# Will this change to a Trainium2 kernel pass its check?

The kernel runs 3 model parts in a row (ast, sdxl, stablelm) on the 8 cores of one Trainium2 chip. It is written with Tile and Bass and kept as a source tree under src/, which a build step joins into one file. The check builds it, runs it in the instruction-level simulator with the race detector on, and compares the outputs with a reference. The source before the change passes.

## The change

~~~diff
--- a/src/ast/attention.py
+++ b/src/ast/attention.py
@@ -20,6 +20,7 @@
             here = slice(at, at + size)
             ahead.added(at, size, s.do("dve", env.nc.vector.tensor_copy, x[:, here], env.tile("a.xin")[:, here]))
         ahead.end()
+        heads.prepare(s)
 def gather(env, i):
     Gathered(env, f"a{i}.1", cfg.COLS, cfg.GATHER_WAVES).send()
 def attend(env, i, cols):
--- a/src/ast/layer.py
+++ b/src/ast/layer.py
@@ -1,5 +1,5 @@
 from src.ast import attention, config as cfg, mlp, weights
-from src.common import consts, heads, publish
+from src.common import consts, publish
 def loads(env):
     parts = (("wqkv", weights.qkv), ("wof", weights.out), ("wup", weights.up), ("wdown", weights.down))
     return [(f"a{i}.{name}", lambda i=i, make=make: make(env, i)) for i in range(cfg.LAYERS) for name, make in parts]
@@ -23,5 +23,4 @@
     consts.load(env)
     cols.load_first()
     attention.first(env, cols)
-    heads.prepare(env)
 
--- a/src/common/heads.py
+++ b/src/common/heads.py
@@ -14,12 +14,12 @@
         Buffer("v", [PART, TOKENS // PART, SLOTS, PART], BF16, first, last),
         *(Buffer(f"vt{i}", [PART, TOKENS], BF16, first, last) for i in (0, 1)),
     ]
-def prepare(env):
-    memset = env.nc.vector.memset
-    memset(env.tile("k")[HEAD:], 0.0)
-    memset(env.tile("k")[HEAD : HEAD + 1], 1.0)
-    memset(env.tile("v")[:, :, :, HEAD:], 1.0)
-    memset(env.tile("q")[HEAD:], 0.0)
+def prepare(s):
+    tile, memset = s.env.tile, s.env.nc.vector.memset
+    zero = s.do("dve", memset, tile("k")[HEAD:], 0.0)
+    s.do("dve", memset, tile("k")[HEAD : HEAD + 1], 1.0, needs=(zero,))
+    s.do("dve", memset, tile("q")[HEAD:], 0.0)
+    s.do("dve", memset, tile("v")[:, :, :, HEAD:], 1.0)
 def clear_maxima(env):
     env.nc.vector.memset(env.tile("q")[HEAD : HEAD + 1], 0.0)
 class PairSplit:
--- a/src/schedule.py
+++ b/src/schedule.py
@@ -1,6 +1,6 @@
 STAGES = (
     ["setup", "a0.norm", "a.vectors", "a0.qkv", "a0.attn", "s.vectors", "l.vectors", "a0.out", "a0.mnorm", "a0.up", "a0.down", "s.columns", "a0.sum"]
-    + ["a1.norm", "s.memory", "a1.qkv", "a1.attn", "a1.out", "a1.mnorm", "a1.up", "a1.down", "l.tables", "a1.sum"]
+    + ["a1.norm", "s.memory", "a1.qkv", "a1.attn", "a1.out", "a1.mnorm", "a1.up", "a1.down", "l.tables", "s.heads", "a1.sum"]
     + ["s.norm", "s.qkv", "s.attn", "s.out", "a.publish", "s.cross", "s.cout", "s.mnorm", "s.up", "s.down", "s.sum"]
     + ["l.norm", "s.publish", "l.qkv", "l.attn", "l.out", "l.end"]
 )
--- a/src/sdxl/config.py
+++ b/src/sdxl/config.py
@@ -12,7 +12,8 @@
 EPS = "eps5"
 PAIR, ALL = ("core_a", "core_b"), ("core_a", "core_b", "hbm")
 SHARDING = {
-    **{f"sdxl_w_{n}": (None, PAIR) for n in ("q", "k", "v", "ck", "cv")},
+    **{f"sdxl_w_{n}": (None, PAIR) for n in ("q", "k", "v")},
+    **{f"sdxl_w_{n}": (None, ALL) for n in ("ck", "cv")},
     "sdxl_w_gate": (None, ALL),
     "sdxl_b_gate": (ALL,),
     "sdxl_w_up": (None, ALL),
--- a/src/sdxl/cross.py
+++ b/src/sdxl/cross.py
@@ -5,15 +5,12 @@
 from src.common.heads import HIGH, LOW, SCALE
 from src.common.softmax import exponential, negated_max
 from src.sdxl import config as cfg, mlp
-from src.sdxl.memory import place
 PAIRS = cfg.WIDTH // PART
 PER = 5
 def key(env, head):
-    core, slot = place(head)
-    return env.tile("s.cks")[:, core, slot, :]
+    return env.tile("s.ck")[:, head % 2, head // 2, :]
 def value(env, head):
-    core, slot = place(head)
-    return env.tile("s.cvs")[:, core, slot, :]
+    return env.tile("s.cv")[:, head, :]
 def follow(env, cols):
     columns = env.tile("s.ch")
     return Follow(env, env.tile("s.x")[:], env.tile("s.cn")[:], "work1", cfg.EPS, lambda k: columns[:, k, :], cfg.COLS // 2, lambda k: cols.col("g_c", k), lambda k: cols.col("b_c", k))
--- a/src/sdxl/layer.py
+++ b/src/sdxl/layer.py
@@ -14,6 +14,7 @@
         "s.vectors": lambda: cols.load(),
         "s.columns": lambda: cols.turn(),
         "s.memory": lambda: memory.make(env),
+        "s.heads": lambda: memory.spread(env),
         "s.norm": lambda: (attention.gather(env), enter(env, env.tile("y0"))),
         "s.qkv": lambda: attention.attend(env),
         "s.attn": lambda: attention.send(env),
--- a/src/sdxl/memory.py
+++ b/src/sdxl/memory.py
@@ -1,30 +1,30 @@
-from src.common.heads import HIGH, LOW
 from src.common.matmul import accumulate
-from src.common.project import weights_first
-from src.common.shapes import BF16, F32, HEAD, PART
+from src.common.shapes import BF16, CORES, F32, HEAD, PART
 from src.sdxl import config as cfg
+EACH = cfg.WIDTH // CORES
 def make(env):
-    nc, raw, mem, weight = env.nc, env.tile("s.memr"), env.tile("s.mem"), env.tile("s.wckv")
+    nc, raw, mem, weight, mine = env.nc, env.tile("s.memr"), env.tile("s.mem"), env.tile("s.wckv"), env.tile("s.kv")
     for first in range(0, cfg.MEM_COLS, 8):
         turned = env.arena.psum("one", [PART, 8, PART], BF16)
         for j in range(8):
             nc.tensor.transpose(turned[:, j, :], raw[:, (first + j) * PART : (first + j + 1) * PART], env.tile("ident")[:])
         nc.vector.tensor_copy(mem[:, first : first + 8, :], turned[:])
-    k, v = env.tile("s.ck"), env.tile("s.cv")
+    out = env.arena.psum("one", [PART, 512], F32)
+    accumulate(env, out[:, : 2 * EACH], [(mem[:, j, :], weight[:, j, :]) for j in range(cfg.MEM_COLS)])
+    nc.vector.tensor_copy(mine[:], out[:, : 2 * EACH])
+    flat = "p r c -> p (r c)"
+    keys, values = (env.tile(name)[:].rearrange(flat).rearrange("p (r c) -> p r c", r=CORES) for name in ("s.keys", "s.values"))
+    env.exchange.gather([(keys, mine[:, :EACH]), (values, mine[:, EACH:])])
+def spread(env):
+    nc, keys, values, k, v = env.nc, env.tile("s.keys"), env.tile("s.values"), env.tile("s.ck"), env.tile("s.cv")
     nc.vector.memset(k[HEAD : HEAD + 1], 1.0)
     nc.vector.memset(v[:, :, HEAD:], 1.0)
-    for cols, places in ((slice(0, PART), ((LOW, 0), (HIGH, 1))), (slice(PART, cfg.MINE), ((LOW, 2),))):
-        out = weights_first(env, weight, cols, cfg.MEM_COLS, lambda k, _: mem[:, k, :], 1, cfg.MEM)
-        for rows, slot in places:
-            nc.vector.tensor_copy(k[:HEAD, slot, :], out.piece(0, rows))
-    out = env.arena.psum("one", [PART, 512], F32)
-    vals = slice(cfg.MINE, 2 * cfg.MINE)
-    accumulate(env, out[:, : cfg.MINE], [(mem[:, j, :], weight[:, j, vals]) for j in range(cfg.MEM_COLS)])
-    nc.vector.tensor_copy(v[:, :, :HEAD], out[:, : cfg.MINE].rearrange("p (n e) -> p n e", e=HEAD))
-    flat = "p n e -> p (n e)", "p r n e -> p r (n e)"
-    keys, vals = env.tile("s.cks"), env.tile("s.cvs")
-    env.exchange.gather([(keys[:].rearrange(flat[1]), k[:].rearrange(flat[0])), (vals[:].rearrange(flat[1]), v[:].rearrange(flat[0]))])
-def place(head):
-    pair, i = divmod(head, 5)
-    return (2 * pair, i) if i < 3 else (2 * pair + 1, i - 3)
+    flat = keys[:].rearrange("p r c -> p (r c)")
+    for first in range(0, cfg.COLS, 5):
+        turned = env.arena.psum("one", [PART, 8, PART], BF16)
+        for j in range(5):
+            nc.tensor.transpose(turned[:, j, :], flat[:, (first + j) * PART : (first + j + 1) * PART], env.tile("ident")[:])
+        nc.vector.tensor_copy(k[:HEAD, 0, first : first + 5, :], turned[:HEAD, :5, :])
+        nc.vector.tensor_copy(k[:HEAD, 1, first : first + 5, :], turned[HEAD:, :5, :])
+    nc.vector.tensor_copy(v[:, :, :HEAD], values[:].rearrange("p r c -> p (r c)").rearrange("p (n e) -> p n e", e=HEAD))
 
--- a/src/sdxl/plan.py
+++ b/src/sdxl/plan.py
@@ -5,16 +5,17 @@
 from src.sdxl import config as cfg
 COLUMNS = 6 * cfg.COLS + 2 * cfg.HIDDEN
 WAVES = (4, 3, 2, 1)
-SLOTS = cfg.WHOLE + 1
 def memory():
+    each = cfg.WIDTH // CORES
     return [
-        Buffer("s.wckv", [PART, cfg.MEM_COLS, 2 * cfg.MINE], BF16, "a0.up", "s.memory"),
+        Buffer("s.wckv", [PART, cfg.MEM_COLS, 2 * each], BF16, "a0.up", "s.memory"),
         Buffer("s.memr", [PART, cfg.MEM_COLS * PART], BF16, "a0.up", "s.memory"),
         Buffer("s.mem", [PART, cfg.MEM_COLS, PART], BF16, "s.memory", "s.memory"),
-        Buffer("s.ck", [HEAD + 1, SLOTS, cfg.MEM], BF16, "s.memory", "a1.qkv"),
-        Buffer("s.cv", [PART, SLOTS, HEAD + 1], BF16, "s.memory", "a1.qkv"),
-        Buffer("s.cks", [HEAD + 1, CORES, SLOTS, cfg.MEM], BF16, "s.memory", "s.cross"),
-        Buffer("s.cvs", [PART, CORES, SLOTS, HEAD + 1], BF16, "s.memory", "s.cross"),
+        Buffer("s.kv", [PART, 2 * each], BF16, "s.memory", "a1.qkv"),
+        Buffer("s.keys", [PART, CORES, each], BF16, "a0.up", "s.heads"),
+        Buffer("s.values", [PART, CORES, each], BF16, "a0.up", "s.heads"),
+        Buffer("s.ck", [HEAD + 1, 2, cfg.COLS, cfg.MEM], BF16, "s.heads", "s.cross"),
+        Buffer("s.cv", [PART, 2 * cfg.COLS, HEAD + 1], BF16, "s.heads", "s.cross"),
     ]
 def cross():
     pairs = cfg.WIDTH // PART
--- a/src/sdxl/weights.py
+++ b/src/sdxl/weights.py
@@ -1,6 +1,6 @@
 from src.common.columns import Columns
 from src.common.heads import PairSplit
-from src.common.shapes import HEAD, PART
+from src.common.shapes import CORES, HEAD, PART
 from src.sdxl import config as cfg
 from src.sdxl.plan import COLUMNS
 BY_BLOCK = "(k p) c -> p k c"
@@ -15,8 +15,9 @@
     tile = env.tile("s.wqkv")
     return two(env, tile, "k", 0, 256) + two(env, tile, "q", 128, 320) + two(env, tile, "v", 384, 512)
 def cross_memory(env):
-    tile = env.tile("s.wckv")
-    return [(env.tile("s.memr")[:], env.ins["sdxl_mem"][:, :])] + two(env, tile, "ck", 0, 128) + two(env, tile, "cv", 192, 320)
+    tile, each = env.tile("s.wckv"), cfg.WIDTH // CORES
+    halves = [(tile[:, :, i * each : (i + 1) * each], env.ins[f"sdxl_w_{n}"].rearrange(BY_BLOCK, p=PART)) for i, n in enumerate(("ck", "cv"))]
+    return [(env.tile("s.memr")[:], env.ins["sdxl_mem"][:, :]), *halves]
 def out(env):
     size = cfg.WHOLE * HEAD
     view = env.ins["sdxl_w_o"].rearrange("(j r) c -> r j c", r=2 * size + HEAD)
--- a/src/stablelm/attention.py
+++ b/src/stablelm/attention.py
@@ -25,7 +25,7 @@
         s.warm(banks.flat(0), cfg.WARM)
         work = Projection(s, banks, cols, Gathered(env, "l", cfg.COLS, cfg.GATHER_WAVES))
         heads = Heads(s, banks, work.ready, outs)
-        work.run([lambda i=i: heads.scores(i) for i in range(cfg.HEADS)])
+        work.run([lambda i=i: heads.scores(i) for i in (0, 1)])
         heads.run()
 def send(env):
     env.exchange.gather([(env.tile(f"l.mall{j}")[:], env.tile(f"l.m{j}")[:]) for j in range(BLOCKS)])
--- a/src/stablelm/causal.py
+++ b/src/stablelm/causal.py
@@ -66,14 +66,14 @@
     def run(self):
         n = len(self.outs)
         self.turn(0)
-        self.turn(1)
         for i in range(n):
             self.weigh(i)
+            if i:
+                self.divide(i - 1)
             if i + 2 < n:
-                self.turn(i + 2)
-            if i:
-                self.sum(i - 1)
-                self.divide(i - 1)
-        self.sum(n - 1)
+                self.scores(i + 2)
+            if i + 1 < n:
+                self.turn(i + 1)
+            self.sum(i)
         self.divide(n - 1)
 
--- a/src/stablelm/plan.py
+++ b/src/stablelm/plan.py
@@ -18,8 +18,8 @@
         Buffer("l.mask", [PART, 2, PART], BF16, "l.tables", "l.qkv"),
         Buffer("l.odd.raw", [SHARD, WINDOW + PART], F32, "l.vectors", "l.tables"),
         Buffer("l.odd", [SHARD, WINDOW + PART], BF16, "l.tables", "l.out"),
-        Buffer("l.cos", [PART, cfg.TOKENS], F32, "l.tables", "l.qkv"),
-        Buffer("l.sin", [PART, cfg.TOKENS], F32, "l.tables", "l.qkv"),
+        Buffer("l.cos", [PART, cfg.TOKENS], BF16, "l.tables", "l.qkv"),
+        Buffer("l.sin", [PART, cfg.TOKENS], BF16, "l.tables", "l.qkv"),
     ]
 def buffers():
     return [
@@ -31,7 +31,7 @@
         Buffer("l.wqkv", [PART, cfg.COLS, 3 * cfg.MINE], BF16, "s.up", "l.qkv"),
         Buffer("l.wo", [PART, cfg.COLS, cfg.MINE], BF16, "s.up", "l.out"),
         *(Buffer(f"l.flat{i}", [PART, cfg.TOKENS], BF16, "l.qkv", "l.qkv") for i in range(4)),
-        *(Buffer(f"l.{n}{i}", [PART, cfg.TOKENS], F32, "l.qkv", "l.qkv") for i in range(4) for n in ("straight", "crossed")),
+        *(Buffer(f"l.{n}{i}", [PART, cfg.TOKENS], BF16, "l.qkv", "l.qkv") for i in range(4) for n in ("straight", "crossed")),
         Buffer("l.qbias", [PART, 2], F32, "l.tables", "l.qkv"),
         *(Buffer(f"l.m{i}", [PART, cfg.TOKENS], BF16, "l.qkv", "l.out") for i in range(cfg.MINE // PART)),
         *(Buffer(f"l.mall{i}", [PART, CORES, cfg.TOKENS], BF16, "l.attn", "l.out") for i in range(cfg.MINE // PART)),
--- a/src/stablelm/project.py
+++ b/src/stablelm/project.py
@@ -15,7 +15,7 @@
         for part in most:
             for bank in range(len(ORDER)):
                 self.product(bank, part, part is most[0], False)
-        later = {4: [scores[0]], 5: [scores[1]], 6: scores[2:]}
+        later = {4: [scores[0]], 5: [scores[1]], 6: []}
         for bank, (kind, j) in enumerate(ORDER):
             made = self.product(bank, final, False, True)
             follow = self.values(j, bank, made) if kind == "v" else self.rotate(kind, j, bank, made)
@@ -35,16 +35,16 @@
         bias, scale = (self.cols.col("b_k", j), 1.0) if kind == "k" else (env.tile("l.qbias")[:, j : j + 1], SCALE)
         out = s.do("act", nc.scalar.activation, flat[:], self.banks.flat(bank)[:, :n], ACT.Identity, bias=bias, scale=scale, needs=(made,))
         self.banks.release(bank, 1, out)
-        along = s.do("pool", nc.gpsimd.tensor_tensor, out=straight[:], in0=flat[:], in1=env.tile("l.cos")[:], op=ALU.mult, needs=(out,))
+        along = s.do("dve", nc.vector.tensor_tensor, out=straight[:], in0=flat[:], in1=env.tile("l.cos")[:], op=ALU.mult, needs=(out,))
         def follow():
             other = 6 + bank % 2
             swapped = s.matmul(self.banks.flat(other)[:, :n], env.tile("l.rotate")[:], flat[:], needs=(out, *self.banks.needs(other)), mark=True)
             cross = s.do("dve", nc.vector.tensor_tensor, out=crossed[:], in0=self.banks.flat(other)[:, :n], in1=env.tile("l.sin")[:], op=ALU.mult, needs=(swapped,))
             self.banks.release(other, 1, cross)
-            for i, (engine, queue) in enumerate((("dve", nc.vector), ("pool", nc.gpsimd))):
+            for i in (0, 1):
                 rows, slot = slice(i * HEAD, (i + 1) * HEAD), 2 * j + i
-                token = s.do(engine, queue.tensor_tensor, out=env.tile(kind)[:HEAD, slot, :n], in0=straight[rows, :], in1=crossed[rows, :], op=ALU.add, needs=(along, cross))
-                self.ready[kind, slot] = token
+                dst = env.tile(kind)[:HEAD, slot, :n]
+                self.ready[kind, slot] = s.do("dve", nc.vector.tensor_tensor, out=dst, in0=straight[rows, :], in1=crossed[rows, :], op=ALU.add, needs=(along, cross))
         return follow
     def values(self, j, bank, made):
         s, env, nc, n = self.s, self.env, self.env.nc, cfg.TOKENS
~~~

## Review

The diff rewrites run in src/stablelm/causal.py so that scores(i + 2) is issued from inside the loop, while src/stablelm/project.py now issues only scores 0 and 1. This look, from that hunk, asks which banks, tiles and waits scores, turn, weigh, sum and divide use.

~~~text
$ cat -n src/stablelm/causal.py | sed -n '1,80p'
1	from src.common.shapes import ACT, ALU, AXIS, HEAD, PART
2	from src.stablelm import config as cfg
3	from src.stablelm.plan import ROWS
4	N = cfg.TOKENS
5	LATE = 256
6	class Heads:
7	    def __init__(self, s, banks, ready, outs):
8	        self.s, self.env, self.banks, self.ready, self.outs = s, s.env, banks, ready, outs
9	        self.mask, self.ident = s.env.tile("l.mask"), s.env.tile("ident")
10	        self.least, self.row, self.weighed, self.summed, self.mixed = {}, {}, {}, {}, {}
11	    def work(self, name, i):
12	        return self.env.tile(f"{name}{i % 2}")
13	    def masked(self, out, lhs, rhs, at, kind, needs):
14	        size = out.shape[0]
15	        self.s.matmul(out, lhs, rhs, True, False, needs)
16	        return self.s.matmul(out[:, at : at + size], self.ident[:size, :size], self.mask[:size, kind, :size], False, True, mark=True)
17	    def score(self, i, b):
18	        s, (at, size), bank = self.s, ROWS[b], b % 2
19	        out = self.banks.flat(bank)[:size, : at + size]
20	        q, k = self.env.tile("q")[:, i, at : at + size], self.env.tile("k")[:, i, : at + size]
21	        made = self.masked(out, q, k, at, 0, (self.ready["q", i], self.ready["k", i], *self.banks.needs(bank)))
22	        neg = self.least_of(i, b)[:size]
23	        self.least[i] = s.do("dve", self.env.nc.vector.tensor_reduce, out=neg, in_=out, axis=AXIS.X, op=ALU.max, negate=True, needs=(made,))
24	        self.banks.release(bank, 1, self.least[i])
25	    def least_of(self, i, b):
26	        column = i % 2 * len(ROWS) + b
27	        return self.env.tile(f"neg{i // 2}")[:, column : column + 1]
28	    def turn(self, i):
29	        s, bank = self.s, 6 + i % 2
30	        row, needs = self.banks.flat(bank)[:1, :N], (self.least[i], *self.banks.needs(bank))
31	        for b, (at, size) in enumerate(ROWS):
32	            turned = s.matmul(row[:, at : at + size], self.least_of(i, b)[:size], self.ident[:size, :size], needs=needs, mark=b == len(ROWS) - 1)
33	        self.row[i] = s.do("dve", self.env.nc.vector.tensor_copy, self.env.tile("q")[HEAD : HEAD + 1, i, :N], row, needs=(turned,))
34	        self.banks.release(bank, 1, self.row[i])
35	    def place(self, i, b):
36	        first = 2 + i % 2 * 2
37	        return (first, 0) if b == 0 else (first + 1, (b - 1) * LATE)
38	    def weigh(self, i):
39	        s, weights, outs, made = self.s, self.work("weights", i), [], []
40	        for b, (at, size) in enumerate(ROWS):
41	            bank, column = self.place(i, b)
42	            outs.append(self.banks.flat(bank)[:size, column : column + N - at])
43	            needs = (self.row[i], *(self.banks.needs(bank) if column == 0 else ()))
44	            made.append(self.masked(outs[b], self.env.tile("k")[:, i, at : at + size], self.env.tile("q")[:, i, at:N], 0, 1, needs))
45	        for b, (at, size) in enumerate(ROWS):
46	            needs = (made[0] if b == 0 else made[-1], self.summed.get(i - 2))
47	            token = s.do("act", self.env.nc.scalar.activation, weights[:size, b, at:N], outs[b], ACT.Exp, needs=needs)
48	            self.weighed[i, b] = token
49	        for b in range(len(ROWS)):
50	            self.banks.release(self.place(i, b)[0], 1, token)
51	    def sum(self, i):
52	        s, weights, bank = self.s, self.work("weights", i), 6 + i % 2
53	        for b, (at, size) in enumerate(ROWS):
54	            needs = (self.weighed[i, b], self.ready["v", i // 2], *(self.banks.needs(bank) if b == 0 else ()))
55	            last = b == len(ROWS) - 1
56	            self.summed[i] = s.matmul(self.banks.flat(bank)[:, at:N], self.env.tile("v")[:size, b, i, :], weights[:size, b, at:N], b == 0, last, needs, last)
57	    def divide(self, i):
58	        s, nc, rinv, sums = self.s, self.env.nc, self.work("rinv", i)[:, :N], self.banks.flat(6 + i % 2)
59	        log = s.do("act", nc.scalar.activation, rinv, sums[HEAD:, :N], ACT.Ln, needs=(self.summed[i], self.mixed.get(i - 2)))
60	        inverse = s.do("act", nc.scalar.activation, rinv, rinv, ACT.Exp, scale=-1.0, needs=(log,))
61	        self.mixed[i] = s.do("dve", nc.vector.tensor_tensor, out=self.outs[i], in0=sums[:HEAD, :N], in1=rinv, op=ALU.mult, needs=(inverse,))
62	        self.banks.release(6 + i % 2, 1, self.mixed[i], inverse)
63	    def scores(self, i):
64	        for b in range(len(ROWS)):
65	            self.score(i, b)
66	    def run(self):
67	        n = len(self.outs)
68	        self.turn(0)
69	        self.turn(1)
70	        for i in range(n):
71	            self.weigh(i)
72	            if i + 2 < n:
73	                self.turn(i + 2)
74	            if i:
75	                self.sum(i - 1)
76	                self.divide(i - 1)
77	        self.sum(n - 1)
78	        self.divide(n - 1)
~~~

Lines 17 to 62 show scores using banks 0 and 1, weigh banks 2 to 5, turn and sum both 6 + i % 2, each waiting through banks.needs; score, turn and weigh call banks.release themselves, and divide frees the bank that sum filled. This look, from the names banks.needs and release, asks where they are defined and who else calls them.

~~~text
$ grep -rnE 'def needs|def release|def flat|banks\.release\(|^ROWS|^class (Banks|Stream|Score|.*Schedule)|^    def do\(' src
src/sdxl/attention.py:30:        banks.release(4, 2, keys[1])
src/sdxl/attention.py:31:        banks.release(6, 2, queries[3])
src/sdxl/attention.py:32:        banks.release(2, 2, keys[2], queries[4])
src/common/norm.py:46:            self.banks.release(bank, 1, token)
src/common/section.py:51:    def do(self, engine, call, *args, needs=(), **kwargs):
src/common/units.py:34:        self.banks.release(bank, 2, self.least)
src/common/units.py:42:        self.banks.release(bank, 1, self.row[i])
src/common/units.py:51:        self.banks.release(bank, 2, token)
src/common/units.py:69:        self.banks.release(bank, 1, self.mixed[i], self.inverse)
src/common/banks.py:4:class Banks:
src/common/banks.py:13:    def flat(self, bank):
src/common/banks.py:15:    def needs(self, bank, count=1):
src/common/banks.py:17:    def release(self, bank, count, *tokens):
src/common/stream.py:2:class Stream:
src/common/mlp.py:14:            self.banks.release(bank, 2, token)
src/common/mlp.py:22:            self.banks.release(bank, 2, token)
src/common/mlp.py:40:            banks.release(bank, 2, token)
src/common/qkv.py:23:    banks.release(bank, 2, flat)
src/common/qkv.py:33:        banks.release(bank, 1, tokens[-1])
src/ast/attention.py:36:        banks.release(4, 2, *keys)
src/ast/attention.py:37:        banks.release(6, 2, *queries)
src/build.py:175:    def needs(a, b, seen):  # whether loading a needs b loaded first
src/stablelm/causal.py:24:        self.banks.release(bank, 1, self.least[i])
src/stablelm/causal.py:34:        self.banks.release(bank, 1, self.row[i])
src/stablelm/causal.py:50:            self.banks.release(self.place(i, b)[0], 1, token)
src/stablelm/causal.py:62:        self.banks.release(6 + i % 2, 1, self.mixed[i], inverse)
src/stablelm/project.py:37:        self.banks.release(bank, 1, out)
src/stablelm/project.py:43:            self.banks.release(other, 1, cross)
src/stablelm/project.py:61:            self.banks.release(bank, 1, token)
src/stablelm/plan.py:6:ROWS = blocks(cfg.TOKENS, PART)
~~~

The grep placed needs at src/common/banks.py:15 and release at line 17, with do at src/common/section.py:51. This look, from those lines, asks what release stores: whether it replaces or adds tokens, and what needs hands back for a bank.

~~~text
$ cat -n src/common/banks.py | sed -n '1,40p'
1	from src.common.shapes import F32, PART
2	TILES = ((0, 2), (2, 2), (4, 2), (6, 2))
3	COLUMNS = 512
4	class Banks:
5	    def __init__(self, env):
6	        self.tiles = [(first, count, env.arena.banks(first, [PART, count, COLUMNS], F32)) for first, count in TILES]
7	        self.free = [()] * 8
8	    def view(self, bank, count=1):
9	        for first, n, tile in self.tiles:
10	            if first <= bank and bank + count <= first + n:
11	                return tile[:, bank - first : bank - first + count, :]
12	        raise AssertionError((bank, count))
13	    def flat(self, bank):
14	        return self.view(bank)[:, 0, :]
15	    def needs(self, bank, count=1):
16	        return [token for i in range(bank, bank + count) for token in self.free[i]]
17	    def release(self, bank, count, *tokens):
18	        for i in range(bank, bank + count):
19	            self.free[i] = tokens
~~~

The same grep put do at src/common/section.py:51, the call by which heads.prepare now issues its memsets inside the first section. This look asks how do, matmul and needs turn tokens into semaphore waits, and what orders a section with the code before and after it.

~~~text
$ cat -n src/common/section.py | sed -n '1,80p'
1	ENGINES = ("pe", "act", "dve", "pool")
2	class Token:
3	    def __init__(self, engine, value):
4	        self.engine, self.value = engine, value
5	class Semaphores:
6	    def __init__(self, env, sets=2):
7	        self.sets = [{e: env.tc.alloc_semaphore(f"section{i}_{e}") for e in ENGINES} for i in range(sets)]
8	        self.turn = 0
9	    def take(self):
10	        self.turn += 1
11	        return self.sets[self.turn % len(self.sets)]
12	class Section:
13	    def __init__(self, env, name):
14	        self.env, self.name, self.sems = env, name, env.semaphores.take()
15	        nc = env.nc
16	        self.queues = {"pe": nc.tensor, "act": nc.scalar, "dve": nc.vector, "pool": nc.gpsimd}
17	        self.count, self.seen, self.tiles = dict.fromkeys(ENGINES, 0), {}, {}
18	        self.last = {e: {} for e in ENGINES}
19	        self.open = {e: set() for e in ENGINES}
20	    def __enter__(self):
21	        self.done = {}
22	        self.body = self.env.tc.tile_critical(name=self.name, done=self.done)
23	        self.body.__enter__()
24	        return self
25	    def __exit__(self, *error):
26	        assert error[0] or not any(self.open.values()), f"{self.name}: the last matmul does not count"
27	        for engine in ENGINES:
28	            for name, value in self.last[engine].items():
29	                self.done.setdefault((self.sems[engine], value), []).append(self.tiles[name][:])
30	            if self.count[engine]:
31	                self.done.setdefault((self.sems[engine], self.count[engine]), [])
32	        return self.body.__exit__(*error)
33	    def need(self, engine, *tokens):
34	        for token in tokens:
35	            if token is not None and self.seen.get((engine, token.engine), 0) < token.value:
36	                self.queues[engine].wait_ge(self.sems[token.engine], token.value)
37	                self.seen[engine, token.engine] = token.value
38	    def touch(self, engine, aps):
39	        for ap in aps:
40	            name = getattr(getattr(ap, "tensor", None), "name", None)
41	            if name in self.env.arena.by_tensor:
42	                self.tiles[name] = self.env.arena.by_tensor[name]
43	                self.open[engine].add(name)
44	    def mark(self, engine, instruction):
45	        instruction.then_inc(self.sems[engine], 1)
46	        self.count[engine] += 1
47	        for name in self.open[engine]:
48	            self.last[engine][name] = self.count[engine]
49	        self.open[engine].clear()
50	        return Token(engine, self.count[engine])
51	    def do(self, engine, call, *args, needs=(), **kwargs):
52	        if engine == "pool" and self.count[engine]:
53	            needs = (*needs, Token(engine, self.count[engine]))
54	        self.need(engine, *needs)
55	        self.touch(engine, (*args, *kwargs.values()))
56	        return self.mark(engine, call(*args, **kwargs))
57	    def matmul(self, out, lhs, rhs, start=True, stop=True, needs=(), mark=False):
58	        self.need("pe", *needs)
59	        self.touch("pe", (out, lhs, rhs))
60	        instruction = self.env.nc.tensor.matmul(out, lhsT=lhs, rhs=rhs, start=start, stop=stop)
61	        return self.mark("pe", instruction) if mark else None
62	    def accumulate(self, out, pairs, needs=(), start=True, stop=True, mark=True):
63	        last, token = len(pairs) - 1, None
64	        for i, (lhs, rhs) in enumerate(pairs):
65	            token = self.matmul(out, lhs, rhs, start and i == 0, stop and i == last, needs if i == 0 else (), mark and i == last)
66	        return token
67	    def warm(self, out, count, needs=()):
68	        zeros = self.env.tile("zeros")
69	        for i in range(count):
70	            self.matmul(out, zeros[:, : out.shape[0]], zeros[:, : out.shape[1]], needs=needs, mark=i == count - 1)
~~~

Lines 15 to 19 of banks.py answer that release replaces the tokens and needs returns the latest ones; section.py lines 33 to 37 wait for tokens already issued. Open hazards: bank 6 or 7 overwritten, dropped pool waits, BF16 tables, gathered tiles arriving early, SBUF overlap. This look, from the diff, asks how src/stablelm/project.py orders banks and later.

~~~text
$ cat -n src/stablelm/project.py | sed -n '1,64p'
1	from src.common.heads import SCALE
2	from src.common.shapes import ACT, ALU, HEAD, PART
3	from src.stablelm import config as cfg
4	from src.stablelm.plan import ROWS
5	SPAN = -(-cfg.TOKENS // cfg.SENT)
6	WIDE = SPAN * cfg.SENT
7	BLOCKS = cfg.MINE // PART
8	ORDER = (("k", 0), ("q", 0), ("k", 1), ("q", 1), ("v", 0), ("v", 1))
9	class Projection:
10	    def __init__(self, s, banks, cols, source):
11	        self.s, self.env, self.banks, self.cols, self.source = s, s.env, banks, cols, source
12	        self.ready = {}
13	    def run(self, scores):
14	        *most, final = self.source.rounds()
15	        for part in most:
16	            for bank in range(len(ORDER)):
17	                self.product(bank, part, part is most[0], False)
18	        later = {4: [scores[0]], 5: [scores[1]], 6: scores[2:]}
19	        for bank, (kind, j) in enumerate(ORDER):
20	            made = self.product(bank, final, False, True)
21	            follow = self.values(j, bank, made) if kind == "v" else self.rotate(kind, j, bank, made)
22	            later.setdefault(bank + 1, []).insert(0, follow)
23	            for call in later.get(bank, ()):
24	                call()
25	        for call in later[len(ORDER)]:
26	            call()
27	    def product(self, bank, part, begin, end):
28	        kind, j = ORDER[bank]
29	        at, weight = "kqv".index(kind) * cfg.MINE + j * PART, self.env.tile("l.wqkv")
30	        pairs = [(weight[:, k, at : at + PART], self.source.tokens(k, slice(0, SPAN))) for k in part]
31	        return self.s.accumulate(self.banks.flat(bank)[:, :WIDE], pairs, (), begin, end, end)
32	    def rotate(self, kind, j, bank, made):
33	        s, env, nc, n = self.s, self.env, self.env.nc, cfg.TOKENS
34	        flat, straight, crossed = (env.tile(f"l.{name}{bank}") for name in ("flat", "straight", "crossed"))
35	        bias, scale = (self.cols.col("b_k", j), 1.0) if kind == "k" else (env.tile("l.qbias")[:, j : j + 1], SCALE)
36	        out = s.do("act", nc.scalar.activation, flat[:], self.banks.flat(bank)[:, :n], ACT.Identity, bias=bias, scale=scale, needs=(made,))
37	        self.banks.release(bank, 1, out)
38	        along = s.do("pool", nc.gpsimd.tensor_tensor, out=straight[:], in0=flat[:], in1=env.tile("l.cos")[:], op=ALU.mult, needs=(out,))
39	        def follow():
40	            other = 6 + bank % 2
41	            swapped = s.matmul(self.banks.flat(other)[:, :n], env.tile("l.rotate")[:], flat[:], needs=(out, *self.banks.needs(other)), mark=True)
42	            cross = s.do("dve", nc.vector.tensor_tensor, out=crossed[:], in0=self.banks.flat(other)[:, :n], in1=env.tile("l.sin")[:], op=ALU.mult, needs=(swapped,))
43	            self.banks.release(other, 1, cross)
44	            for i, (engine, queue) in enumerate((("dve", nc.vector), ("pool", nc.gpsimd))):
45	                rows, slot = slice(i * HEAD, (i + 1) * HEAD), 2 * j + i
46	                token = s.do(engine, queue.tensor_tensor, out=env.tile(kind)[:HEAD, slot, :n], in0=straight[rows, :], in1=crossed[rows, :], op=ALU.add, needs=(along, cross))
47	                self.ready[kind, slot] = token
48	        return follow
49	    def values(self, j, bank, made):
50	        s, env, nc, n = self.s, self.env, self.env.nc, cfg.TOKENS
51	        vt, out = env.tile(f"vt{j}")[:, :n], self.banks.flat(bank)[:, : len(ROWS) * PART].rearrange("p (b c) -> p b c", c=PART)
52	        flat = s.do("act", nc.scalar.activation, vt, self.banks.flat(bank)[:, :n], ACT.Identity, bias=self.cols.col("b_v", j), needs=(made,))
53	        def follow():
54	            for b, (at, size) in enumerate(ROWS):
55	                turned = s.matmul(out[:size, b, :], vt[:, at : at + size], env.tile("ident")[:], needs=(flat,), mark=b == len(ROWS) - 1)
56	            whole = cfg.TOKENS // PART
57	            for size, part in ((PART, slice(0, whole)), (cfg.TOKENS % PART, slice(whole, whole + 1))):
58	                dst = env.tile("v")[:size, part, 2 * j : 2 * j + 2, :HEAD]
59	                token = s.do("act", nc.scalar.copy, dst, out[:size, part, :].rearrange("p b (n e) -> p b n e", e=HEAD), needs=(turned,))
60	            self.ready["v", j] = token
61	            self.banks.release(bank, 1, token)
62	        return follow
~~~

Lines 18 to 26 and 40 to 47 show every token for head slots 2 and 3 set before run starts, and both adds kept their waits on along and cross. This look, from the BF16 l.cos and l.sin hunk, asks where those tables are written, and where gather and Arena are defined.

~~~text
$ grep -rnE 'l\.cos|l\.sin|def gather|class (Exchange|Arena|Gathered)|def (psum|banks|tile|enter|advance|stage)\(|heads\.(prepare|clear_maxima|buffers)|memory\.make|STAGES|Buffer\(f?"(s\.w|q|k|l\.odd)' src
src/main.py:13:from src.schedule import FIRST, LAST, STAGES
src/main.py:28:        *heads.buffers(FIRST, LAST),
src/main.py:38:        env.arena = Arena(tc, stack, all_buffers(), STAGES, SBUF_BYTES)
src/sdxl/layer.py:16:        "s.memory": lambda: memory.make(env),
src/sdxl/layer.py:29:def enter(env, before):
src/sdxl/mlp.py:14:def gather(env):
src/sdxl/plan.py:11:        Buffer("s.wckv", [PART, cfg.MEM_COLS, 2 * cfg.MINE], BF16, "a0.up", "s.memory"),
src/sdxl/plan.py:22:        Buffer("s.wcq", [PART, cfg.COLS, cfg.WIDTH], BF16, "s.qkv", "s.cross"),
src/sdxl/plan.py:23:        Buffer("s.wco", [PART, cfg.COLS, cfg.WIDTH], BF16, "s.out", "s.cout"),
src/sdxl/plan.py:40:        Buffer("s.wqkv", [PART, cfg.COLS, 3 * cfg.MINE], BF16, "a1.up", "s.qkv"),
src/sdxl/plan.py:41:        Buffer("s.wof", [PART, CORES, cfg.WIDTH], BF16, "s.qkv", "s.out"),
src/sdxl/plan.py:42:        Buffer("s.wos", [HEAD, CORES // 2, cfg.WIDTH], BF16, "s.qkv", "s.out"),
src/sdxl/plan.py:43:        Buffer("s.wgate", [PART, cfg.COLS, cfg.HIDDEN * PART], BF16, "s.out", "s.up"),
src/sdxl/plan.py:44:        Buffer("s.wup", [PART, cfg.COLS, cfg.HIDDEN * PART], BF16, "s.out", "s.up"),
src/sdxl/plan.py:45:        Buffer("s.wdown", [PART, cfg.HIDDEN, cfg.WIDTH], BF16, "s.out", "s.up"),
src/sdxl/attention.py:15:def gather(env):
src/sdxl/attention.py:48:    heads.clear_maxima(env)
src/schedule.py:1:STAGES = (
src/schedule.py:7:FIRST, LAST = STAGES[0], STAGES[-1]
src/schedule.py:9:    assert set(work) == set(STAGES), set(work) ^ set(STAGES)
src/schedule.py:10:    for stage in STAGES:
src/common/arena.py:28:class Arena:
src/common/arena.py:40:    def tile(self, name):
src/common/arena.py:45:    def banks(self, first, shape, dtype=F32):
src/common/arena.py:47:    def psum(self, group, shape, dtype=F32):
src/common/gathered.py:14:class Gathered:
src/common/env.py:10:    def tile(self, name):
src/common/exchange.py:5:class Exchange:
src/common/exchange.py:18:    def gather(self, pairs):
src/common/heads.py:12:        Buffer("q", [PART, UNITS, UNIT], BF16, first, last),
src/common/heads.py:13:        Buffer("k", [PART, SLOTS, TOKENS], BF16, first, last),
src/ast/layer.py:26:    heads.prepare(env)
src/ast/mlp.py:15:def gather(env, i):
src/ast/attention.py:23:def gather(env, i):
src/ast/attention.py:51:    heads.clear_maxima(env)
src/stablelm/project.py:38:        along = s.do("pool", nc.gpsimd.tensor_tensor, out=straight[:], in0=flat[:], in1=env.tile("l.cos")[:], op=ALU.mult, needs=(out,))
src/stablelm/project.py:42:            cross = s.do("dve", nc.vector.tensor_tensor, out=crossed[:], in0=self.banks.flat(other)[:, :n], in1=env.tile("l.sin")[:], op=ALU.mult, needs=(swapped,))
src/stablelm/plan.py:19:        Buffer("l.odd.raw", [SHARD, WINDOW + PART], F32, "l.vectors", "l.tables"),
src/stablelm/plan.py:20:        Buffer("l.odd", [SHARD, WINDOW + PART], BF16, "l.tables", "l.out"),
src/stablelm/plan.py:21:        Buffer("l.cos", [PART, cfg.TOKENS], F32, "l.tables", "l.qkv"),
(42 lines in all)
~~~

The grep gave Arena at src/common/arena.py:28, Exchange at src/common/exchange.py:5, and no writer of l.cos among the 40 lines printed. This look, from the Buffer hunks that add s.keys with a0.up as its first stage, asks how Arena places buffers, when it frees bytes, and whether tiles can share them.

~~~text
$ cat -n src/common/arena.py | sed -n '1,80p'
1	from src.common.shapes import F32
2	ALIGN = 64
3	class Buffer:
4	    def __init__(self, name, shape, dtype, first, last):
5	        self.name, self.shape, self.dtype = name, shape, dtype
6	        self.first, self.last = first, last
7	        size = 4 if dtype == F32 else 2
8	        for n in shape[1:]:
9	            size *= n
10	        self.bytes = -(-size // ALIGN) * ALIGN
11	        self.offset = None
12	def place(buffers, stages):
13	    number = {s: i for i, s in enumerate(stages)}
14	    spans = {b.name: (number[b.first], number[b.last]) for b in buffers}
15	    done, top = [], 0
16	    for b in sorted(buffers, key=lambda b: (spans[b.name][0] - spans[b.name][1], -b.bytes)):
17	        lo, hi = spans[b.name]
18	        busy = sorted((o.offset, o.offset + o.bytes) for o in done if spans[o.name][0] <= hi and lo <= spans[o.name][1])
19	        at = 0
20	        for start, end in busy:
21	            if at + b.bytes <= start:
22	                break
23	            at = max(at, end)
24	        b.offset = at
25	        done.append(b)
26	        top = max(top, at + b.bytes)
27	    return top
28	class Arena:
29	    def __init__(self, tc, stack, buffers, stages, limit):
30	        used = place(buffers, stages)
31	        assert used <= limit, f"SBUF plan takes {used} of {limit} bytes per partition"
32	        self.used, self.buffers, self.live = used, {b.name: b for b in buffers}, {}
33	        assert len(self.buffers) == len(buffers)
34	        self.by_tensor, self.turn = {}, dict.fromkeys(GROUPS, 0)
35	        self.pool = stack.enter_context(tc.sbuf_pool(name="arena", bufs=1))
36	        self.psum_pool = stack.enter_context(tc.psum_pool(name="banks", bufs=1))
37	    def known(self, tile):
38	        self.by_tensor[tile[:].tensor.name] = tile
39	        return tile
40	    def tile(self, name):
41	        if name not in self.live:
42	            b = self.buffers[name]
43	            self.live[name] = self.known(self.pool.tile(b.shape, b.dtype, name=name.replace(".", "_"), offset=b.offset))
44	        return self.live[name]
45	    def banks(self, first, shape, dtype=F32):
46	        return self.known(self.psum_pool.tile(shape, dtype, name=f"bank{first}", offset=first * BANK_BYTES))
47	    def psum(self, group, shape, dtype=F32):
48	        firsts = GROUPS[group]
49	        self.turn[group] += 1
50	        return self.banks(firsts[self.turn[group] % len(firsts)], shape, dtype)
51	BANK_BYTES = 2048
52	GROUPS = {"wide": (0, 2), "one": (4, 5, 6, 7)}
~~~

The grep also gave Exchange at src/common/exchange.py:5 with gather at line 18. This look, from the hunk that gathers into s.keys and s.values, asks which semaphores count the arrivals, in which slot each core's part lands, and what keeps a fast core from writing too early.

~~~text
$ cat -n src/common/exchange.py | sed -n '1,60p'
1	from concourse import mybir
2	from concourse.libnrt import CoreAddress, get_dma_mask_from_physical, logical_to_physical_core_id
3	from src.common.shapes import CORES
4	EVERYONE = [list(range(CORES))]
5	class Exchange:
6	    def __init__(self, env):
7	        self.env, self.last, self.sent = env, None, 0
8	    def send(self, waves, kind, pattern, settle=False):
9	        tc = self.env.tc
10	        targets = [dst for wave in waves for dst, _ in wave]
11	        with tc.collective(replica_groups=EVERYONE, shared_outs=targets, sems=len(waves)) as group:
12	            for i, (arrived, wave) in enumerate(zip(group.sems, waves)):
13	                count = 0
14	                for dst, src in wave:
15	                    count += group.remote_dma_broadcast_einops(dst, src, remote_sem=arrived, **{kind: pattern})
16	                held = settle and i == len(waves) - 1
17	                self.last = group.wait_inc(arrived, count, acquire=[dst for dst, _ in wave], block_collective=held)
18	    def gather(self, pairs):
19	        self.send([[pair] for pair in pairs], "repeat", "R p f -> S p R f")
20	    def swap(self, waves, settle=False):
21	        self.send(waves, "rearrange", "R p S f -> S p R f", settle)
22	    def on_first(self, work):
23	        for arm in self.env.tc.SwitchCoreId([mybir.EngineType.SP]):
24	            if arm.logical % CORES == 0:
25	                work(self.env.nc.sync)
26	    def to_first(self, pairs):
27	        tc, targets = self.env.tc, [dst for dst, _ in pairs]
28	        self.sent += 1
29	        with (
30	            tc.issue_after(self.last.ins),
31	            tc.collective(replica_groups=EVERYONE, shared_outs=targets, sems=len(pairs), stream=("first", self.sent)) as group,
32	        ):
33	            for arm in tc.SwitchCoreId([mybir.EngineType.Pool]):
34	                rank = arm.logical % CORES
35	                chip = [logical_to_physical_core_id(arm.logical - rank + r, arm.node_id_4) for r in range(CORES)]
36	                masks = [get_dma_mask_from_physical(core, chip[0]) for core in chip]
37	                first = CoreAddress.from_physical(chip[0])
38	                if not rank:
39	                    group.wait_entry_barrier(synchronizes=[])
40	                for arrived, (dst, src) in zip(group.sems, pairs):
41	                    if rank:
42	                        group.remote_dma(dst[:, rank - 1, :], src, remote_sem=arrived, pid=first.pnc, routing_id=first.rid, dma_engine_mask=masks[rank])
43	                    else:
44	                        group.wait_inc(arrived, sum(mask.bit_count() for mask in masks[1:]), acquire=[dst])
~~~

Arena lines 12 to 27 give disjoint bytes to overlapping stage spans; Exchange lines 8 to 19 hand s.keys and s.values to tc.collective as shared_outs, whose protection is unread. This look, from the l.cos hunk, asks what writes the tables in src/stablelm.

~~~text
$ grep -rnE 'cos|sin\b|\{n\}|\{name\}|dma|odd\.raw|rotate"|TOKENS =|HEADS =|MINE =|COLS =|"l\.q|heads\.scores|rinv' src/stablelm
src/stablelm/config.py:3:COLS = WIDTH // PART
src/stablelm/config.py:4:TOKENS = 320
src/stablelm/config.py:6:HEADS = 32 // CORES
src/stablelm/config.py:7:MINE = HEADS * HEAD
src/stablelm/config.py:14:    **{f"stablelm_w_{n}": (None, ALL) for n in ("q", "k", "v", "o")},
src/stablelm/config.py:15:    **{f"stablelm_b_{n}": (ALL,) for n in ("q", "k", "v")},
src/stablelm/layer.py:11:        "l.qkv": lambda: attention.attend(env, cols),
src/stablelm/causal.py:12:        return self.env.tile(f"{name}{i % 2}")
src/stablelm/causal.py:58:        s, nc, rinv, sums = self.s, self.env.nc, self.work("rinv", i)[:, :N], self.banks.flat(6 + i % 2)
src/stablelm/causal.py:59:        log = s.do("act", nc.scalar.activation, rinv, sums[HEAD:, :N], ACT.Ln, needs=(self.summed[i], self.mixed.get(i - 2)))
src/stablelm/causal.py:60:        inverse = s.do("act", nc.scalar.activation, rinv, rinv, ACT.Exp, scale=-1.0, needs=(log,))
src/stablelm/causal.py:61:        self.mixed[i] = s.do("dve", nc.vector.tensor_tensor, out=self.outs[i], in0=sums[:HEAD, :N], in1=rinv, op=ALU.mult, needs=(inverse,))
src/stablelm/project.py:34:        flat, straight, crossed = (env.tile(f"l.{name}{bank}") for name in ("flat", "straight", "crossed"))
src/stablelm/project.py:35:        bias, scale = (self.cols.col("b_k", j), 1.0) if kind == "k" else (env.tile("l.qbias")[:, j : j + 1], SCALE)
src/stablelm/project.py:38:        along = s.do("pool", nc.gpsimd.tensor_tensor, out=straight[:], in0=flat[:], in1=env.tile("l.cos")[:], op=ALU.mult, needs=(out,))
src/stablelm/project.py:41:            swapped = s.matmul(self.banks.flat(other)[:, :n], env.tile("l.rotate")[:], flat[:], needs=(out, *self.banks.needs(other)), mark=True)
src/stablelm/project.py:42:            cross = s.do("dve", nc.vector.tensor_tensor, out=crossed[:], in0=self.banks.flat(other)[:, :n], in1=env.tile("l.sin")[:], op=ALU.mult, needs=(swapped,))
src/stablelm/plan.py:17:        Buffer("l.rotate", [PART, PART], BF16, "l.tables", "l.qkv"),
src/stablelm/plan.py:18:        Buffer("l.mask", [PART, 2, PART], BF16, "l.tables", "l.qkv"),
src/stablelm/plan.py:19:        Buffer("l.odd.raw", [SHARD, WINDOW + PART], F32, "l.vectors", "l.tables"),
src/stablelm/plan.py:21:        Buffer("l.cos", [PART, cfg.TOKENS], F32, "l.tables", "l.qkv"),
src/stablelm/plan.py:22:        Buffer("l.sin", [PART, cfg.TOKENS], F32, "l.tables", "l.qkv"),
src/stablelm/plan.py:26:        *columns.buffers("l", COLUMNS, "l.vectors", "l.tables", "l.qkv"),
src/stablelm/plan.py:29:        *gathered.buffers("l", cfg.COLS, cfg.GATHER_WAVES, cfg.SENT, "s.sum", "l.qkv", "s.down"),
src/stablelm/plan.py:31:        Buffer("l.wqkv", [PART, cfg.COLS, 3 * cfg.MINE], BF16, "s.up", "l.qkv"),
src/stablelm/plan.py:33:        *(Buffer(f"l.flat{i}", [PART, cfg.TOKENS], BF16, "l.qkv", "l.qkv") for i in range(4)),
src/stablelm/plan.py:34:        *(Buffer(f"l.{n}{i}", [PART, cfg.TOKENS], F32, "l.qkv", "l.qkv") for i in range(4) for n in ("straight", "crossed")),
src/stablelm/plan.py:35:        Buffer("l.qbias", [PART, 2], F32, "l.tables", "l.qkv"),
src/stablelm/plan.py:36:        *(Buffer(f"l.m{i}", [PART, cfg.TOKENS], BF16, "l.qkv", "l.out") for i in range(cfg.MINE // PART)),
src/stablelm/attention.py:28:        work.run([lambda i=i: heads.scores(i) for i in range(cfg.HEADS)])
src/stablelm/attention.py:53:            queue.dma_start(out=out[:, : cfg.MINE], in_=mine)
src/stablelm/attention.py:54:            queue.dma_start(out=out[:, cfg.MINE :].rearrange("p (r c) -> p r c", c=cfg.MINE), in_=others)
src/stablelm/weights.py:8:    return [(tile[:, :, j * cfg.MINE : (j + 1) * cfg.MINE], env.ins[f"stablelm_w_{n}"].rearrange(BY_BLOCK, p=PART)) for j, n in enumerate("kqv")]
src/stablelm/weights.py:17:            self.add(name, (env.ins[f"stablelm_{name}"].rearrange("(k p) -> k p", p=PART), 0))
src/stablelm/weights.py:18:assert cfg.MINE == 4 * HEAD
src/stablelm/rotary.py:19:    nc.sync.dma_start(out=env.tile("l.raw")[:], in_=nc.inline_tensor(constants(), name="rotary_table")[:, :])
src/stablelm/rotary.py:22:    nc.sync.dma_start(out=env.tile("l.masks")[:], in_=masks[:, :, :])
src/stablelm/rotary.py:26:    nc.sync.dma_start(out=env.tile("l.odd.raw")[:], in_=nc.inline_tensor(odd, name="odd_table")[:, :])
src/stablelm/rotary.py:27:    for i, name in enumerate(("cos", "sin")):
src/stablelm/rotary.py:29:            nc.sync.dma_start(out=env.tile("l.angles")[:size, i, b, :], in_=env.ins[f"stablelm_{name}"][at : at + size, :])
(45 lines in all)
~~~

The grep led to src/stablelm/rotary.py lines 19 to 29, which load angles named cos and sin; no line printed so far writes l.cos itself. This look, from those lines, asks whether the BF16 tables get a copy that converts, a transpose into PSUM of another dtype, or a DMA that keeps bytes.

~~~text
$ cat -n src/stablelm/rotary.py | sed -n '10,60p'
10	    for head in range(0, PART, HEAD):
11	        for j in range(LOW):
12	            low, high = head + j, head + LOW + j
13	            table[high, low], table[low, high] = -1.0, 1.0
14	            table[j, PART + low] = table[j, PART + high] = 1.0
15	        table[head + cfg.TURNED : head + HEAD, 2 * PART] = 1.0
16	    return table
17	def load(env):
18	    nc = env.nc
19	    nc.sync.dma_start(out=env.tile("l.raw")[:], in_=nc.inline_tensor(constants(), name="rotary_table")[:, :])
20	    upper = np.triu(np.full((PART, PART), NEVER, np.float32), 1)
21	    masks = nc.inline_tensor(np.stack([upper, upper.T], 1), name="causal_table")
22	    nc.sync.dma_start(out=env.tile("l.masks")[:], in_=masks[:, :, :])
23	    odd = np.zeros((SHARD, WINDOW + PART), np.float32)
24	    for i in range(cfg.SENT):
25	        odd[2 * i + 1, EARLIEST + i] = 1.0
26	    nc.sync.dma_start(out=env.tile("l.odd.raw")[:], in_=nc.inline_tensor(odd, name="odd_table")[:, :])
27	    for i, name in enumerate(("cos", "sin")):
28	        for b, (at, size) in enumerate(blocks(cfg.TOKENS, PART)):
29	            nc.sync.dma_start(out=env.tile("l.angles")[:size, i, b, :], in_=env.ins[f"stablelm_{name}"][at : at + size, :])
30	def tables(env, cols):
31	    cols.turn()
32	    nc, angles, turned, raw = env.nc, env.tile("l.angles"), env.tile("l.turned"), env.tile("l.raw")
33	    nc.vector.tensor_scalar_mul(env.tile("l.qbias")[:], env.tile("l.cols")[:, cols.at["b_q"] : cols.at["b_q"] + 2], SCALE)
34	    nc.vector.tensor_copy(env.tile("l.odd")[:], env.tile("l.odd.raw")[:])
35	    nc.vector.tensor_copy(env.tile("l.mask")[:], env.tile("l.masks")[:])
36	    nc.vector.tensor_copy(env.tile("l.rotate")[:], raw[:, :PART])
37	    nc.vector.tensor_copy(env.tile("l.pick")[:], raw[:LOW, PART : 2 * PART])
38	    for i, name in enumerate(("cos", "sin")):
39	        columns = env.arena.psum("one", [PART, 512], BF16)
40	        for b, (at, size) in enumerate(blocks(cfg.TOKENS, PART)):
41	            nc.tensor.transpose(columns[:LOW, at : at + size], angles[:size, i, b, :], env.tile("ident")[:size, :size])
42	        nc.vector.tensor_copy(turned[:, i, :], columns[:LOW, : cfg.TOKENS])
43	        spread = env.arena.psum("one", [PART, 512], F32)
44	        nc.tensor.matmul(spread[:, : cfg.TOKENS], lhsT=env.tile("l.pick")[:], rhs=turned[:, i, :], start=True, stop=True)
45	        rest = raw[:, 2 * PART + i : 2 * PART + i + 1]
46	        nc.vector.tensor_scalar(out=env.tile(f"l.{name}")[:], in0=spread[:, : cfg.TOKENS], scalar1=rest, scalar2=None, op0=ALU.add)
~~~

Lines 38 to 46 of rotary.py build cos and sin from columns transposed in BF16, and tensor_scalar writes them, so BF16 tables keep those values; only straight and crossed gain rounding. This look, from the s.cks hunk, asks for leftover users of removed names, sizes of MEM and WIDTH, and where Banks are made.

~~~text
$ grep -rnE 's\.(cks|cvs|ck|cv)\b|[^_.]place\(|memory import|heads\.[a-z]|\bMEM\b|MEM_COLS =|^WIDTH|SBUF_BYTES =|Banks\(env|key\(env|value\(env|a1\.sum|a\{i\}\.(sum|down)' src
src/main.py:22:SBUF_BYTES = 212_800
src/main.py:28:        *heads.buffers(FIRST, LAST),
src/sdxl/cross.py:8:from src.sdxl.memory import place
src/sdxl/cross.py:11:def key(env, head):
src/sdxl/cross.py:12:    core, slot = place(head)
src/sdxl/cross.py:13:    return env.tile("s.cks")[:, core, slot, :]
src/sdxl/cross.py:14:def value(env, head):
src/sdxl/cross.py:15:    core, slot = place(head)
src/sdxl/cross.py:16:    return env.tile("s.cvs")[:, core, slot, :]
src/sdxl/cross.py:32:    q, neg, per = env.tile("s.cq"), env.tile("s.cneg"), 512 // cfg.MEM
src/sdxl/cross.py:36:        scores = env.arena.psum("wide", [PART, 2 * per, cfg.MEM], F32)
src/sdxl/cross.py:38:            env.nc.tensor.matmul(scores[:SHARD, j, :], lhsT=q[:HEAD, o, m, :], rhs=key(env, 2 * m + o)[:HEAD], start=True, stop=True)
src/sdxl/cross.py:52:            env.nc.tensor.matmul(scores[:, m // PER, at : at + SHARD], lhsT=key(env, 2 * m + o), rhs=q[:, o, m, :], start=True, stop=True)
src/sdxl/cross.py:61:            nc.tensor.matmul(sums[:, j // PER, j % PER, :], lhsT=weights[:, o, m, :], rhs=value(env, first + j), start=True, stop=True)
src/sdxl/cross.py:82:assert cfg.MEM == PART
src/sdxl/config.py:2:WIDTH = 1280
src/sdxl/config.py:5:MEM = 128
src/sdxl/config.py:6:MEM_COLS = 2048 // PART
src/sdxl/mlp.py:20:        banks = Banks(env)
src/sdxl/plan.py:14:        Buffer("s.ck", [HEAD + 1, SLOTS, cfg.MEM], BF16, "s.memory", "a1.qkv"),
src/sdxl/plan.py:15:        Buffer("s.cv", [PART, SLOTS, HEAD + 1], BF16, "s.memory", "a1.qkv"),
src/sdxl/plan.py:16:        Buffer("s.cks", [HEAD + 1, CORES, SLOTS, cfg.MEM], BF16, "s.memory", "s.cross"),
src/sdxl/plan.py:17:        Buffer("s.cvs", [PART, CORES, SLOTS, HEAD + 1], BF16, "s.memory", "s.cross"),
src/sdxl/plan.py:46:        Buffer("s.n1", [SHARD, cfg.WIDTH], BF16, "a1.sum", "s.norm"),
src/sdxl/plan.py:47:        *gathered.buffers("s.1", cfg.COLS, cfg.GATHER_WAVES, SHARD, "a1.sum", "s.qkv", "a1.mnorm"),
src/sdxl/memory.py:13:    k, v = env.tile("s.ck"), env.tile("s.cv")
src/sdxl/memory.py:17:        out = weights_first(env, weight, cols, cfg.MEM_COLS, lambda k, _: mem[:, k, :], 1, cfg.MEM)
src/sdxl/memory.py:25:    keys, vals = env.tile("s.cks"), env.tile("s.cvs")
src/sdxl/memory.py:27:def place(head):
src/sdxl/attention.py:21:        banks = Banks(env)
src/sdxl/attention.py:48:    heads.clear_maxima(env)
src/schedule.py:3:    + ["a1.norm", "s.memory", "a1.qkv", "a1.attn", "a1.out", "a1.mnorm", "a1.up", "a1.down", "l.tables", "a1.sum"]
src/schedule.py:16:                    env.stream.load(name.replace(".", "_"), make(), env.stream.signals if env.stream.signals > before else 0)
src/common/arena.py:12:def place(buffers, stages):
src/common/arena.py:30:        used = place(buffers, stages)
src/common/arena.py:43:            self.live[name] = self.known(self.pool.tile(b.shape, b.dtype, name=name.replace(".", "_"), offset=b.offset))
src/common/shares.py:35:            banks, at, bank = Banks(env), 0, 0
src/common/rows.py:7:        banks = Banks(env)
src/ast/config.py:3:WIDTH = 768
src/ast/layer.py:13:        "a1.sum": lambda: mlp.add(env, 1, next_norm()),
(61 lines in all)
~~~

The lines printed so far did not show the peak of the SBUF plan or the tolerance; both stay open, as do tc.collective and src/ast/attention.py, which were not read. The reordered loop in causal.py closes on its lines. This step asks whether the changed kernel passes.

## Verdict

1. The change reorders Heads.run, moves rotary work to DVE in BF16, puts heads.prepare into a section, and splits sdxl_w_ck and sdxl_w_cv over 8 cores, with s.heads expanding the result.
2. Banks 6 and 7: release replaces tokens (banks.py 17-19). The new loop issues divide(i-1), whose release holds mixed and inverse (causal.py 62), before turn(i+1) takes that bank; sum(i) then waits for row[i]. Closed.
3. scores(i+2) uses banks 0 and 1, freed by the preceding reduce (24). Slots 2 and 3 are ready after project.py 19-26, least[i+1] exists before turn(i+1), and weigh(i) waits for summed[i-2] (46). Closed.
4. Section waits take issued tokens (section.py 33-37); moved adds keep along and cross. No cycle was found there.
5. The tables come from values already BF16 (rotary.py 39-46). straight and crossed gain rounding; tolerance was not seen, so this is open but likely small.
6. Keys: head 2m+o maps to ck[:, o, m] (cross.py 38, 52). The k memsets that overlap are ordered by needs=(zero,).
7. Arena lines 12-27 separate overlapping spans. Open: the peak against 212,800 bytes, the guard of tc.collective on s.keys, PSUM use around s.heads and the section in ast/attention.py. The old gather had the same form, which closes nothing; these likely hold.
8. No read line makes a hazard fire. The space limit weighs most; passing is likely.

Forecast: passes.

## The check

~~~text
tile_stack_ast_sdxl_stablelm.py: 46 modules, 1807 lines
Relative error of output 0 in the simulator: 3.862e-03
Relative error of output 1 in the simulator: 4.693e-03
Relative error of output 2 in the simulator: 4.715e-03
1 passed
~~~

## What the pass rests on

The check passed, with errors of 3.862e-03, 4.693e-03 and 4.715e-03 on the three outputs. In the changed loop turn(i + 1) takes the bank that divide(i - 1) has just released. This look asks where the library raises RaceCondition, and so whether PSUM accesses by PE and DVE are compared.

~~~text
$ grep -rnE 'RaceCondition|race_detect|happens.before|vector.clock' lib/concourse
(library or docs, not printed)
~~~

This look reads the end of the changed src/stablelm/causal.py, from the hunk that rewrote run. It asks in which order the lines of the loop now stand, and whether the release line in divide still occurs once, so that PE's dependence on the DVE read can be worked through head by head.

~~~text
$ cat -n src/stablelm/causal.py | sed -n '51,80p'
51	    def sum(self, i):
52	        s, weights, bank = self.s, self.work("weights", i), 6 + i % 2
53	        for b, (at, size) in enumerate(ROWS):
54	            needs = (self.weighed[i, b], self.ready["v", i // 2], *(self.banks.needs(bank) if b == 0 else ()))
55	            last = b == len(ROWS) - 1
56	            self.summed[i] = s.matmul(self.banks.flat(bank)[:, at:N], self.env.tile("v")[:size, b, i, :], weights[:size, b, at:N], b == 0, last, needs, last)
57	    def divide(self, i):
58	        s, nc, rinv, sums = self.s, self.env.nc, self.work("rinv", i)[:, :N], self.banks.flat(6 + i % 2)
59	        log = s.do("act", nc.scalar.activation, rinv, sums[HEAD:, :N], ACT.Ln, needs=(self.summed[i], self.mixed.get(i - 2)))
60	        inverse = s.do("act", nc.scalar.activation, rinv, rinv, ACT.Exp, scale=-1.0, needs=(log,))
61	        self.mixed[i] = s.do("dve", nc.vector.tensor_tensor, out=self.outs[i], in0=sums[:HEAD, :N], in1=rinv, op=ALU.mult, needs=(inverse,))
62	        self.banks.release(6 + i % 2, 1, self.mixed[i], inverse)
63	    def scores(self, i):
64	        for b in range(len(ROWS)):
65	            self.score(i, b)
66	    def run(self):
67	        n = len(self.outs)
68	        self.turn(0)
69	        for i in range(n):
70	            self.weigh(i)
71	            if i:
72	                self.divide(i - 1)
73	            if i + 2 < n:
74	                self.scores(i + 2)
75	            if i + 1 < n:
76	                self.turn(i + 1)
77	            self.sum(i)
78	        self.divide(n - 1)
~~~

The grep pointed to lib/concourse/race_detector.pyi, lines 41 to 54, for RaceCondition, SemaphoreRace and PsumBankConflict. The kernel lines show divide(i - 1) standing before turn(i + 1), and line 62 once. This look asks what a PSUM bank conflict is.

~~~text
$ cat -n lib/concourse/race_detector.pyi | sed -n '1,80p'
(library or docs, not printed)
~~~

race_detector.pyi lines 44 to 49 define PsumBankConflict, a subclass of RaceCondition; one of its cases is a pair of unordered accesses by two engines, reads among them, that meet in the same PSUM bank and the same group of 32 partitions. Removing the release in divide leaves turn(3) with the older tokens of bank 7. This run asks whether that one release orders PE after the DVE read.

The release at causal.py line 62 makes turn(i + 1) wait until DVE has read the sums of head i - 1 in the same bank. Without it, bank 7 keeps row[1]. turn(3) then waits for row[1] and least[3], both issued on DVE before mixed[1], so PE may write partition 0 of bank 7 while DVE reads sums[:HEAD]. turn(2) stays covered, because scores(3) reuses bank 0 after a DVE reduce that follows mixed[0]. The kernel should fail with a data race.

~~~diff
--- a/src/stablelm/causal.py
+++ b/src/stablelm/causal.py
@@ -59,7 +59,6 @@
         log = s.do("act", nc.scalar.activation, rinv, sums[HEAD:, :N], ACT.Ln, needs=(self.summed[i], self.mixed.get(i - 2)))
         inverse = s.do("act", nc.scalar.activation, rinv, rinv, ACT.Exp, scale=-1.0, needs=(log,))
         self.mixed[i] = s.do("dve", nc.vector.tensor_tensor, out=self.outs[i], in0=sums[:HEAD, :N], in1=rinv, op=ALU.mult, needs=(inverse,))
-        self.banks.release(6 + i % 2, 1, self.mixed[i], inverse)
     def scores(self, i):
         for b in range(len(ROWS)):
             self.score(i, b)
~~~

A data race is likely, reported as RaceCondition or PsumBankConflict, on PSUM bank 7 in the l.qkv stage between the PE matmul of causal.py line 32 for head 3 and the DVE read of line 61 for head 1.

~~~text
tile_stack_ast_sdxl_stablelm.py: 46 modules, 1806 lines
E   concourse.bass_interp.WorkerRaceCondition: Worker process crashed during simulation: 1 (exit code 1), 2 (exit code 1), 3 (exit code 1), 4 (exit code 1), 5 (exit code 1), 6 (exit code 1), 7 (exit code 1), 8 (exit code 1)
E   Worker 1 raised bass_rust.PsumBankConflict: PSUM bank conflict (core 0): DVE READ(bank6_5028) and the earlier PE WRITE(bank6_5028) both use PSUM bank 7, partitions 0-31, and nothing orders them: the earlier instruction is PE instruction #2122 and engine DVE is only synchronized with PE instructions through #2120. Two engines may not access one 2048-byte PSUM bank within the same 32-partition quadrant at the same time, reads included and whether or not their bytes overlap (here partitions 0-0 on PE and 0-63 on DVE): the bank is one single-ported RAM per partition and the hardware does not arbitrate. On trn2 the NEFF runs to completion and NRT reports TRAINIUM_NC_ERROR_TYPE_PSUM_COLLISION (NRT_EXEC_COMPLETED_WITH_ERR, code 1004), a colliding read can return corrupted data and a colliding Activation or DVE write is mostly dropped; measured for every pairing of a PE write, an Activation read or write and a DVE read or write in one block, clean across quadrants and across banks. Order the two with a semaphore wait, or put them on different banks. (neuron-cc's scheduler fences such pai
E   Prior Instruction I-5346 :  PE Matmult out=[dt.float32@bank6_5028_set+640:[[1024, 1], [1, 128]]] in=[dt.bfloat16@ident_112_set:[[128, 128], [1, 128]], dt.bfloat16@neg1_356_set+4:[[8, 128], [1, 1]]] start_tensor_calc=True stop_tensor_calc=True tile_size=(128, 32) tile_position=(0, 0)  layer=timed_kernel/l.qkv
E   Current Instruction I-5344 : DVE TensorTensor wait:S[section1_act]>=69 out=[dt.bfloat16@l_m0_5021_set+20480:[[320, 64], [1, 320]]] in=[dt.float32@bank6_5028_set+512:[[1024, 64], [1, 320]], dt.float32@rinv1_452_set:[[384, 64], [1, 320]]] op=AluOpType.mult  update:S[section1_dve]++1 layer=timed_kernel/l.qkv
E   Prior WRITE AP: PhysicalAccessPattern(ap=[[1024, 1], [1, 128]], offset=640, dtype=dt.float32, dynamic_ap_info=None, memref='bank6_5028', memsetref='bank6_5028_set', shape_register=None, bass_ap=None)
E   Current READ AP: PhysicalAccessPattern(ap=[[1024, 64], [1, 320]], offset=512, dtype=dt.float32, dynamic_ap_info=None, memref='bank6_5028', memsetref='bank6_5028_set', shape_register=None, bass_ap=None)
E   Prior Instruction Traceback:
E     File "test_sim_stack_ast_sdxl_stablelm.py", line 1161, in test_tile_stack_ast_sdxl_stablelm
E       _rtest()
E     File "test_sim_stack_ast_sdxl_stablelm.py", line 867, in test_tile_stack_ast_sdxl_stablelm
E       _ret = tile_stack_ast_sdxl_stablelm_kernel(tc, ins, outs)
E     File "src/main.py:47, in tile_stack_ast_sdxl_stablelm_kernel
E       schedule__run(env, work, [*ast_layer__loads(env), *sdxl_layer__loads(env), *stablelm_layer__loads(env)])
E     File "src/schedule.py:13, in schedule__run
E       work[stage]()
E     File "src/stablelm/layer.py:11, in <lambda>
E       "l.qkv": lambda: stablelm_attention__attend(env, cols),
E     File "src/stablelm/attention.py:29, in stablelm_attention__attend
E       heads.run()
E     File "src/stablelm/causal.py:75, in run
E       self.turn(i + 1)
E     File "src/stablelm/causal.py:32, in turn
E       turned = s.matmul(row[:, at : at + size], self.least_of(i, b)[:size], self.ident[:size, :size], needs=needs, mark=b == len(stablelm_plan__ROWS) - 1)
E     File "src/common/section.py:60, in matmul
E       instruction = self.env.nc.tensor.matmul(out, lhsT=lhs, rhs=rhs, start=start, stop=stop)
E   Current Instruction Traceback:
E     File "test_sim_stack_ast_sdxl_stablelm.py", line 1161, in test_tile_stack_ast_sdxl_stablelm
E       _rtest()
E     File "test_sim_stack_ast_sdxl_stablelm.py", line 867, in test_tile_stack_ast_sdxl_stablelm
E       _ret = tile_stack_ast_sdxl_stablelm_kernel(tc, ins, outs)
E     File "src/main.py:47, in tile_stack_ast_sdxl_stablelm_kernel
E       schedule__run(env, work, [*ast_layer__loads(env), *sdxl_layer__loads(env), *stablelm_layer__loads(env)])
E     File "src/schedule.py:13, in schedule__run
E       work[stage]()
E     File "src/stablelm/layer.py:11, in <lambda>
E       "l.qkv": lambda: stablelm_attention__attend(env, cols),
E     File "src/stablelm/attention.py:29, in stablelm_attention__attend
E       heads.run()
E     File "src/stablelm/causal.py:71, in run
E       self.divide(i - 1)
...
E       self.mixed[i] = s.do("dve", nc.vector.tensor_tensor, out=self.outs[i], in0=sums[:common_shapes__HEAD, :stablelm_causal__N], in1=rinv, op=common_shapes__ALU.mult, needs=(inverse,))
E     File "src/common/section.py:56, in do
E       return self.mark(engine, call(*args, **kwargs))
E   (The other workers' errors are in this exception's `raised`, and on stderr.)
1 failed
~~~

## Why

In src/stablelm/causal.py, for i from 1 to n - 2, turn(i + 1) writes the PSUM bank, 6 or 7, that holds the sums of head i - 1. The changed run issues divide(i - 1) first; its release at line 62 stores mixed[i - 1] and inverse, and banks.needs hands them to turn(i + 1). With that line alone removed, the check raised PsumBankConflict on bank 7 between PE's matmul of line 32 for head 3 and DVE's multiply of line 61 for head 1. The runs do not isolate the BF16 tables, the weight split, s.heads or the memset move. In these loops, the versions that held recorded divide's release before the next writer of that bank asked for its tokens; the version without that release failed.

Read before the verdict: src/stablelm/causal.py:1-80, src/common/banks.py:1-40, src/common/section.py:1-80, src/stablelm/project.py:1-64, src/common/arena.py:1-80, src/common/exchange.py:1-60, src/stablelm/rotary.py:10-60.
